# Will this change to a Trainium2 kernel pass its check?

The kernel runs 3 model parts in a row (ast, sdxl, stablelm) on the 8 cores of one Trainium2 chip. It is written with Tile and Bass and kept as a source tree under src/, which a build step joins into one file. The check builds it, runs it in the instruction-level simulator with the race detector on, and compares the outputs with a reference. The source before the change passes.

## The change

~~~diff
--- a/src/common/arena.py
+++ b/src/common/arena.py
@@ -8,11 +8,13 @@
     "lm_product": (0, 1, 2, 3, 4, 5), "lm_turn": (6, 7),
     "lm_scores": (0, 1), "lm_turned": (2, 3), "lm_mixed": (4, 5), "lm_out": (6, 7),
 }
-def place(buffers, stages):
+def place(buffers, stages, late):
     at = {name: i for i, name in enumerate(stages)}
-    placed, offsets = [], {}
-    order = sorted(buffers, key=lambda key: -buffers[key][0])
-    for key in order:
+    placed, offsets, ends = [], {}, []
+    is_late = lambda key: at[buffers[key][2]] >= at[late]
+    for key in sorted(buffers, key=lambda key: (is_late(key), -buffers[key][0])):
+        if is_late(key) and not ends:
+            ends.append(max(o + n for o, n, _, _ in placed))
         size, copies, first, last = buffers[key]
         size = -(-size // ALIGN) * ALIGN
         born, dies = at[first], at[last]
@@ -27,10 +29,10 @@
                 spot = max(spot, hi)
             placed.append((spot, size, born, dies))
             offsets[key].append(spot)
-    return offsets, max(o + n for o, n, _, _ in placed)
+    return offsets, ends[0], max(o + n for o, n, _, _ in placed)
 class Arena:
-    def __init__(self, stack, tc, buffers, stages):
-        self.offsets, self.end = place(buffers, stages)
+    def __init__(self, stack, tc, buffers, stages, late):
+        self.offsets, self.early_end, self.late_end = place(buffers, stages, late)
         self.limits = {key: entry[0] for key, entry in buffers.items()}
         self.turn, self.ring_turn = dict.fromkeys(self.offsets, 0), dict.fromkeys(RINGS, 0)
         self.scope = ""
--- a/src/common/plan.py
+++ b/src/common/plan.py
@@ -6,7 +6,8 @@
     "ident": (2 * P, 1), "eps": (64, 2), "ones": (2 * P, 1), "one": (2, 1), "fuel": (2 * 512, 1), "queries": (2 * 10 * 2 * 96, 1), "pT": (2 * 6 * P, 3), "stats": (6 * 4 * 5, 2), "mv": (8, 4), "rstd": (4, 4),
     "top": (32, 6), "sums": (32, 4), "inv": (32, 4),
 }
-REGIONS = {"r0": 15360, "r1": 15360, "r2": 15360, "r3": 9216, "r4": 8192}
+REGIONS = {"r0": 15360, "r1": 15360, "r2": 15360, "r3": 9216}
+LATE = "sdxl.gate_up"
 RESULTS = {"y0": (768, 768), "y1": (768, 1280)}
 EXCHANGES = 36
 def stages():
--- a/src/common/qkv.py
+++ b/src/common/qkv.py
@@ -15,19 +15,19 @@
         return self.values[g][:, i, h * HEAD : (h + 1) * HEAD]
 def keys_values(env, w_k, w_v, hT, kt, regions, bias_k=None):
     nc, mem, all_ = env.nc, env.mem, Arrived(env, kt, regions)
-    half = kt // 2
+    half, arrivals = kt // 2, []
     for g in range(2):
         ps, kT = project.columns_out(env, w_k, hT, kt, g * half, (g + 1) * half), mem.tile("kT", [P, half, TOK], BF16)
         if bias_k is None:
             nc.vector.tensor_copy(kT[:], ps[:])
         else:
             nc.vector.tensor_tensor(kT[:], ps[:], bias_k[:, g * half : (g + 1) * half].unsqueeze(2).to_broadcast([P, half, TOK]), op=ALU.add)
-        arrival = env.net.gather(all_.keys[g], kT[:].rearrange("p m t -> p (m t)"), "R p f -> S p R f")
+        arrivals.append(env.net.gather(all_.keys[g], kT[:].rearrange("p m t -> p (m t)"), "R p f -> S p R f"))
         v, at = mem.tile("v", [TOK, half * P], BF16), g * half * P
         columns = [(at + n0, at + n1) for n0, n1 in project.blocks(half * P)]
         project.tokens_out(env, w_v, hT, kt, columns, lambda n0, n1, ps: nc.scalar.copy(v[:, n0 - at : n1 - at], ps[:]))
         env.net.gather(all_.values[g], v[:], "R (i j) d -> S (R j) i d", i=TILES)
-    env.stream.hold_for(arrival)
+    env.stream.hold_for(arrivals[0])
     return all_
 def queries(env, w, hT, kt, g, bias=None):
     half = kt // 2
--- a/src/common/stream.py
+++ b/src/common/stream.py
@@ -20,6 +20,8 @@
             self.head = self.base
         at, self.head = self.head, self.head + size
         return at
+    def narrow(self, base):
+        self.base, self.head = base, max(self.head, base)
     def load(self, dram, cuts, run=None):
         env, kt = self.env, dram.shape[0] // P
         run = run or kt
--- a/src/schedule.py
+++ b/src/schedule.py
@@ -12,9 +12,9 @@
 from src.stablelm.config import D as LM_D
 def run(stack, tc, ins, outs):
     env = Env(tc, ins, outs)
-    mem = env.mem = Arena(stack, tc, plan.buffers(), plan.stages())
-    env.stream = Stream(env, mem.end, SBUF_BYTES)
-    print("weight ring:", SBUF_BYTES - mem.end, "bytes")
+    mem = env.mem = Arena(stack, tc, plan.buffers(), plan.stages(), plan.LATE)
+    env.stream = Stream(env, mem.early_end, SBUF_BYTES)
+    print("weight ring:", SBUF_BYTES - mem.early_end, "bytes, later", SBUF_BYTES - mem.late_end)
     env.net = Net(env, stack, plan.REGIONS, plan.RESULTS, plan.EXCHANGES)
     stack.enter_context(tc.manual_schedule())
     acttables.use(env, acttables.EXP)
--- a/src/sdxl/ffn.py
+++ b/src/sdxl/ffn.py
@@ -3,6 +3,7 @@
 from src.common.norm import Stats
 from src.sdxl.config import ARRIVAL, D, DOWN_BLOCKS, DOWN_CUTS, DOWN_PLACES, EPS, KT, MINE, UP_CUTS
 def run(env, x, stats, cols, row, out, at_gates, aside):
+    env.stream.narrow(env.mem.late_end)
     weights = [env.stream.load(env.ins["sdxl_w_" + n], UP_CUTS) for n in ("gate", "up")]
     w_down = env.stream.load(env.ins["sdxl_w_down"], DOWN_CUTS, run=1)
     hT = env.mem.tile("hT", [P, 2, KT, spreadffn.HALF], BF16)
--- a/src/sdxl/memory.py
+++ b/src/sdxl/memory.py
@@ -22,7 +22,7 @@
                 self.env.nc.tensor.transpose(ps[:, k, :], self.src[:, k0 + k :: MEM_KT], self.env.ident[:])
             self.env.copy(self.memT[:, k0 : k0 + 8, :], ps[:], "act" if k0 else "dve")
     def share(self, own, at):
-        out = self.env.net.region("r4", CORES * WIDE, at=at).rearrange("p (r f) -> p r f", r=CORES)
+        out = self.env.net.region("r3", CORES * WIDE, at=at).rearrange("p (r f) -> p r f", r=CORES)
         self.env.net.gather(out, own, "R p f -> S p R f")
         return out
     def make_keys(self):
~~~

## Review

The change splits the arena into early and late parts, removes region r4, moves the hold to the first gather and narrows the weight ring in the sdxl ffn. It gives the stream a narrow method that raises base and head. How does src/common/stream.py take space, wrap, hold and order the reuse of ring bytes?

~~~text
$ cat -n src/common/stream.py | sed -n '1,80p'
1	from src.common.env import BF16, P
2	from src.common.order import after
3	ALIGN = 64
4	class Weight:
5	    def __init__(self, pieces):
6	        self.pieces = pieces
7	    def at(self, k, c0, c1, step=1):
8	        for (k0, k1, n0, n1), view in self.pieces:
9	            if k0 <= k < k1 and n0 <= c0 and c1 <= n1:
10	                return view[:, k - k0, c0 - n0 : c1 - n0 : step]
11	        raise KeyError((k, c0, c1))
12	class Stream:
13	    def __init__(self, env, base, end, in_flight=3):
14	        self.env, self.base, self.end, self.head = env, base, end, base
15	        self.sems = [env.tc.alloc_semaphore("stream%d" % i) for i in range(in_flight)]
16	        self.count, self.gates, self.between = 0, [], {}
17	    def place(self, size):
18	        size = -(-size // ALIGN) * ALIGN
19	        if self.head + size > self.end:
20	            self.head = self.base
21	        at, self.head = self.head, self.head + size
22	        return at
23	    def load(self, dram, cuts, run=None):
24	        env, kt = self.env, dram.shape[0] // P
25	        run = run or kt
26	        tiled = dram.rearrange("(r p i) n -> p r i n", p=P, i=run)
27	        pieces = []
28	        for k0, k1, n0, n1 in cuts:
29	            n = (k1 - k0) * (n1 - n0)
30	            slot = env.mem.pool.tile([P, n], BF16, name="w", offset=self.place(2 * n))
31	            view = slot[:].rearrange("p (k n) -> p k n", k=k1 - k0)
32	            if run == kt:
33	                    src = tiled[:, 0, k0:k1, n0:n1]
34	            else:
35	                view = slot[:].rearrange("p (r i n) -> p r i n", i=run, n=n1 - n0)
36	                src = tiled[:, k0 // run : k1 // run, :, n0:n1]
37	            sem = self.sems[self.count % len(self.sems)]
38	            self.count += 1
39	            with env.tc.tile_critical(name="stream", done={(sem, 16): [slot[:]]}):
40	                for marker in self.gates:
41	                    after(env, env.tc.active_crit_inst, marker)
42	                env.nc.sync.dma_start(out=view, in_=src).then_inc(sem, 16)
43	            self.gates = []
44	            if self.count in self.between:
45	                self.between.pop(self.count).issue(env.nc.sync)
46	            pieces.append(((k0, k1, n0, n1), slot[:].rearrange("p (k n) -> p k n", k=k1 - k0)))
47	        return Weight(pieces)
48	    def load_again(self, dram, full, kt, n):
49	        env, rest = self.env, dram.shape[0] - full * kt
50	        slot = env.mem.pool.tile([P, kt, n], BF16, name="w", offset=self.place(2 * kt * n))
51	        env.nc.gpsimd.memset(slot[64:], 0.0)
52	        sem = self.sems[self.count % len(self.sems)]
53	        self.count += 1
54	        with env.tc.tile_critical(name="stream", done={(sem, 32): [slot[:]]}):
55	            env.nc.sync.dma_start(out=slot[:full], in_=dram[: full * kt, :].rearrange("(p k) n -> p k n", k=kt)).then_inc(sem, 16)
56	            env.nc.sync.dma_start(out=slot[full : full + 1, :rest, :], in_=dram[full * kt :, :].unsqueeze(0)).then_inc(sem, 16)
57	        return Weight([((0, kt, 0, n), slot[:])])
58	    def hold_for(self, marker):
59	        self.gates.append(marker)
~~~

In src/common/stream.py line 42 every load goes on nc.sync and increments one of three semaphores, and lines 40 and 41 make a load wait on gates. Which lines of src/ name a region, a gather, the stream, hold_for or a load?

~~~text
$ grep -rnE 'net\.|stream\.|region\(|"r[0-4]"|hold_for|between|mem\.end' src
src/sdxl/self_attention.py:5:    return {n: env.stream.load(env.ins["sdxl_w_" + n], SQUARE_CUTS) for n in names}
src/sdxl/self_attention.py:15:        env, hT, x, KT, weights, ("r0", "r1"), mem.tile("x_self", [TOK, D], F32), row, busy=14, at_end=source.make, later=later)
src/sdxl/config.py:21:DOWN_PLACES = [("r3", 0), ("r0", 0), ("r1", 0)]
src/sdxl/memory.py:12:        self.w_k, self.w_v = (env.stream.load(env.ins["sdxl_w_c" + n][:, bass.ds(first, WIDE)], [(0, MEM_KT, 0, WIDE)]) for n in "kv")
src/sdxl/memory.py:25:        out = self.env.net.region("r4", CORES * WIDE, at=at).rearrange("p (r f) -> p r f", r=CORES)
src/sdxl/memory.py:26:        self.env.net.gather(out, own, "R p f -> S p R f")
src/sdxl/ffn.py:6:    weights = [env.stream.load(env.ins["sdxl_w_" + n], UP_CUTS) for n in ("gate", "up")]
src/sdxl/ffn.py:7:    w_down = env.stream.load(env.ins["sdxl_w_down"], DOWN_CUTS, run=1)
src/sdxl/ffn.py:11:    halves, arrival = spreadffn.share(env, hT, KT, "r2", ARRIVAL)
src/sdxl/ffn.py:12:    env.stream.hold_for(arrival)
src/sdxl/cross_attention.py:6:    w_q, w_o = (env.stream.load(env.ins["sdxl_w_c" + n], SQUARE_CUTS) for n in "qo")
src/schedule.py:16:    env.stream = Stream(env, mem.end, SBUF_BYTES)
src/schedule.py:17:    print("weight ring:", SBUF_BYTES - mem.end, "bytes")
src/schedule.py:27:    env.stream.between = {1: first, 6: rest, 8: others}
src/schedule.py:41:        at_gates=lambda: env.net.result("y0", y0[:, :AST_D], outs[0])(), aside=lm.aside)
src/schedule.py:42:    lm.run(y1, stats, lambda: env.net.result("y1", y1[:, :SDXL_D], outs[1]))
src/common/spreadffn.py:11:        half = env.net.region(region, n, at=a * n).rearrange("p (r f) -> p r f", r=CORES)
src/common/spreadffn.py:12:        arrival = env.net.gather(half, hT[:, a].rearrange("p k t -> p (k t)"), "R p f -> S p R f")
src/common/spreadffn.py:48:        got[b] = env.net.region(region, n, at=at, rows=TOK).rearrange("p (r d) -> p r d", r=CORES)
src/common/spreadffn.py:49:        env.net.scatter(got[b], part[:], "R (S j) i d -> S (i j) R d", j=16)
src/common/stream.py:16:        self.count, self.gates, self.between = 0, [], {}
src/common/stream.py:44:            if self.count in self.between:
src/common/stream.py:45:                self.between.pop(self.count).issue(env.nc.sync)
src/common/stream.py:58:    def hold_for(self, marker):
src/common/plan.py:9:REGIONS = {"r0": 15360, "r1": 15360, "r2": 15360, "r3": 9216, "r4": 8192}
src/common/exchange.py:11:    def region(self, name, n, at=0, rows=P):
src/common/qkv.py:8:        self.keys = [env.net.region(keys, CORES * self.half * TOK, at=g * CORES * self.half * TOK).rearrange("p (r f) -> p r f", r=CORES) for g in range(2)]
src/common/qkv.py:9:        self.values = [env.net.region(values, TILES * self.half * P, at=g * TILES * self.half * P).rearrange("p (i d) -> p i d", i=TILES) for g in range(2)]
src/common/qkv.py:25:        arrival = env.net.gather(all_.keys[g], kT[:].rearrange("p m t -> p (m t)"), "R p f -> S p R f")
src/common/qkv.py:29:        env.net.gather(all_.values[g], v[:], "R (i j) d -> S (R j) i d", i=TILES)
src/common/qkv.py:30:    env.stream.hold_for(arrival)
src/ast/config.py:9:REGIONS = [("r0", "r1"), ("r2", "r3")]
src/ast/attention.py:7:    weights = {n: env.stream.load(env.ins["ast_w_" + n][i], WHOLE) for n in "kvqo"}
src/ast/ffn.py:6:    w_up = env.stream.load(ins["ast_w_up"][i], UP_CUTS)
src/ast/ffn.py:7:    w_down = env.stream.load(ins["ast_w_down"][i], DOWN_CUTS, run=1)
src/stablelm/layer.py:20:        self.w_o = self.env.stream.load(self.env.ins["stablelm_w_o"], CUTS, run=PAIRS)
src/stablelm/fold.py:19:            first = env.stream.load(w[:SRC, :], [(0, KT, 0, MINE)])
src/stablelm/fold.py:20:            again = env.stream.load_again(w[SRC:, :], FULL, KT, MINE)
src/stablelm/enter.py:13:            half = env.net.region("r2", n, at=g * n).rearrange("p (r f) -> p r f", r=CORES)
src/stablelm/enter.py:14:            env.net.gather(half, zT[:, g * HALF : (g + 1) * HALF, :].rearrange("p k t -> p (k t)"), "R p f -> S p R f")
(46 lines in all)
~~~

Hazards opened: peers' writes into r3 against ast1 values and the down partials; ring bytes against late arena buffers. In src/common/exchange.py, what orders a remote write into a region after its former readers?

~~~text
$ cat -n src/common/exchange.py | sed -n '1,80p'
1	from src.common.env import BF16, CORES, P
2	GROUPS = [list(range(CORES))]
3	class Net:
4	    def __init__(self, env, stack, regions, results, exchanges):
5	        self.env = env
6	        self.tiles = {name: env.mem.tile(name, [P, size // 2], BF16) for name, size in regions.items()}
7	        self.results = {name: env.nc.dram_tensor(name, list(shape), BF16) for name, shape in results.items()}
8	        outs = [tile[:] for tile in self.tiles.values()] + [r[:, :] for r in self.results.values()]
9	        self.cc = stack.enter_context(env.tc.collective(replica_groups=GROUPS, shared_outs=outs, sems=exchanges))
10	        self.free = list(self.cc.sems)
11	    def region(self, name, n, at=0, rows=P):
12	        return self.tiles[name][:rows, at : at + n]
13	    def send(self, out, own, **pattern):
14	        sem = self.free.pop(0)
15	        return sem, self.cc.remote_dma_broadcast_einops(out, own, remote_sem=sem, **pattern), out
16	    def arrived(self, sem, inc, out):
17	        return self.cc.wait_inc(sem, inc, acquire=[out])
18	    def gather(self, out, own, pattern, **sizes):
19	        return self.arrived(*self.send(out, own, repeat=pattern, sizes=sizes or None))
20	    def scatter(self, out, own, pattern, **sizes):
21	        return self.arrived(*self.send(out, own, rearrange=pattern, sizes=sizes or None))
22	    def result(self, name, y, out):
23	        every = self.results[name]
24	        self.gather(every[:, :], y, "R p f -> S (R p) f")
25	        return lambda: self.env.nc.sync.dma_start(out=out[:, :], in_=every[:, :])
~~~

Net tiles are opened once; arrived hands cc.wait_inc the semaphore that send took for that exchange, with the region in acquire=; no line of this file names a region's former readers. The sdxl ffn is where narrow is put. What stands before and after the loads in src/sdxl/ffn.py, and which late tiles are opened there?

~~~text
$ cat -n src/sdxl/ffn.py | sed -n '1,60p'
1	from src.common import acttables, norm, spreadffn
2	from src.common.env import BF16, P
3	from src.common.norm import Stats
4	from src.sdxl.config import ARRIVAL, D, DOWN_BLOCKS, DOWN_CUTS, DOWN_PLACES, EPS, KT, MINE, UP_CUTS
5	def run(env, x, stats, cols, row, out, at_gates, aside):
6	    weights = [env.stream.load(env.ins["sdxl_w_" + n], UP_CUTS) for n in ("gate", "up")]
7	    w_down = env.stream.load(env.ins["sdxl_w_down"], DOWN_CUTS, run=1)
8	    hT = env.mem.tile("hT", [P, 2, KT, spreadffn.HALF], BF16)
9	    norm.to_features(env, x, D, stats, EPS, cols["g_m"], cols["b_m"], hT[:].rearrange("p a k t -> p k a t"))
10	    acttables.use(env, acttables.GELU)
11	    halves, arrival = spreadffn.share(env, hT, KT, "r2", ARRIVAL)
12	    env.stream.hold_for(arrival)
13	    at_gates()
14	    hid = spreadffn.hidden(env, halves, KT, MINE // P, weights, (cols["b_gate"], cols["b_up"]), aside)
15	    acttables.use(env, acttables.EXP)
16	    stats = Stats(env, out.shape[0])
17	    again = {0: out[:, :512], 1: out[:, 512:768]}
18	    spreadffn.down(env, x, row, hid, w_down, DOWN_BLOCKS, DOWN_PLACES, out, stats, lambda b: b in again and stats.add(again[b]))
19	    return stats
~~~

Sizes of the weights and the constants of D, KT and MINE enter the ring offsets. What values does src/sdxl/config.py give for the cuts, the places and the dimensions?

~~~text
$ cat -n src/sdxl/config.py | sed -n '1,60p'
1	D = 1280
2	KT = D // 128
3	HEADS = 20
4	HIDDEN = 5120
5	MINE = HIDDEN // 8
6	MEM_D = 2048
7	MEM_KT = MEM_D // 128
8	EPS = 1e-5
9	ARRIVAL = 34
10	MEM_PAIRS = 2
11	EIGHTHS = ("core_a", "core_b", "hbm")
12	SHARDS = {
13	    "sdxl_w_gate": (None, EIGHTHS), "sdxl_b_gate": (EIGHTHS,),
14	    "sdxl_w_up": (None, EIGHTHS), "sdxl_b_up": (EIGHTHS,),
15	    "sdxl_w_down": (EIGHTHS, None),
16	}
17	SQUARE_CUTS = [(k, k + 5, n, n + D // 2) for n in (0, D // 2) for k in (0, 5)]
18	UP_CUTS = [(0, 5, 0, MINE), (5, 10, 0, MINE)]
19	DOWN_CUTS = [(0, 3, 0, D), (3, 5, 0, D)]
20	DOWN_BLOCKS = [(0, 512), (512, 1024), (1024, 1280)]
21	DOWN_PLACES = [("r3", 0), ("r0", 0), ("r1", 0)]
~~~

What does src/stablelm/fold.py, whose loads the grep printed, open, and when?

~~~text
$ cat -n src/stablelm/fold.py | sed -n '1,70p'
1	from src.common.env import ALU, BF16, F32, P
2	from src.stablelm.config import AGAIN, FULL, KT, MINE, PAIRS, SRC
3	REST = AGAIN - FULL * KT
4	class Folded:
5	    def __init__(self, env, small):
6	        mem, self.env = env.mem, env
7	        self.vectors = mem.tile("g_b", [P, 2, 2, KT], BF16)
8	        for j, name in enumerate(("stablelm_g_a", "stablelm_b_a")):
9	            v = env.ins[name]
10	            small.add(self.vectors, self.vectors[:, j, 0, :], v[:SRC].rearrange("(p k) -> p k", p=P))
11	            small.add(self.vectors, self.vectors[:FULL, j, 1, :], v[SRC : SRC + FULL * KT].rearrange("(p k) -> p k", k=KT))
12	            small.add(self.vectors, self.vectors[FULL : FULL + 1, j, 1, :REST], v[SRC + FULL * KT :].unsqueeze(0))
13	    def clear(self):
14	        self.env.nc.vector.memset(self.vectors[:], 0.0)
15	    def load(self):
16	        env, self.parts = self.env, []
17	        for n in "qkv":
18	            w = env.ins["stablelm_w_" + n]
19	            first = env.stream.load(w[:SRC, :], [(0, KT, 0, MINE)])
20	            again = env.stream.load_again(w[SRC:, :], FULL, KT, MINE)
21	            self.parts.append((first, again))
22	    def weights(self):
23	        env, mem = self.env, self.env.mem
24	        self.gains = mem.tile("gains", [P, 2, KT], F32)
25	        env.nc.vector.tensor_copy(self.gains[:], self.vectors[:, 0])
26	        self.tile = mem.tile("folded", [P, 3, KT, MINE], BF16)
27	    def fold(self, u):
28	        (which, k), nc = divmod(u, KT), self.env.nc
29	        first, again = self.parts[which]
30	        out = self.tile[:, which, k, :]
31	        t = self.env.mem.tile("scaled", [P, MINE], F32)
32	        nc.vector.tensor_scalar(t[:], first.at(k, 0, MINE), self.gains[:, 0, k : k + 1], None, op0=ALU.mult)
33	        nc.vector.scalar_tensor_tensor(out, again.at(k, 0, MINE), self.gains[:, 1, k : k + 1], t[:], op0=ALU.mult, op1=ALU.add)
34	    def biases(self, cols):
35	        env, nc, mem = self.env, self.env.nc, self.env.mem
36	        ps, out = mem.bank([P, 3 * PAIRS], F32), mem.tile("bias", [P, 3 * PAIRS], F32)
37	        for which, parts in enumerate(self.parts):
38	            for m in range(PAIRS):
39	                for j, part in enumerate(parts):
40	                    for k in range(KT):
41	                        nc.tensor.matmul(
42	                            ps[:, which * PAIRS + m : which * PAIRS + m + 1], lhsT=part.at(k, m * P, (m + 1) * P), rhs=self.vectors[:, 1, j, k : k + 1],
43	                            start=j == 0 and k == 0, stop=j == 1 and k == KT - 1)
44	        nc.vector.tensor_tensor(out[:], ps[:], cols, op=ALU.add)
45	        return out
~~~

Which loads and calls of the fold does src/stablelm/layer.py make, and in which of aside, run and the constructor?

~~~text
$ cat -n src/stablelm/layer.py | sed -n '1,60p'
1	from src.common.vectors import Columns
2	from src.stablelm import attention, enter, qkv
3	from src.stablelm.config import CUTS, KT, PAIRS
4	from src.stablelm.fold import Folded
5	from src.stablelm.out import Output
6	from src.stablelm.tables import Tables
7	from src.common.warm import keep_warm
8	FOLDS = 3 * KT
9	class Layer:
10	    def __init__(self, env, small):
11	        self.env, env.mem.scope, self.folds = env, "lm", 0
12	        self.cols = Columns(env, small, {}, {n: env.ins["stablelm_" + n] for n in ("b_q", "b_k", "b_v")})
13	        self.folded, self.tables = Folded(env, small), Tables(env, small)
14	    def scoped(self, work):
15	        before, self.env.mem.scope = self.env.mem.scope, "lm"
16	        work()
17	        self.env.mem.scope = before
18	    def load(self):
19	        self.folded.load()
20	        self.w_o = self.env.stream.load(self.env.ins["stablelm_w_o"], CUTS, run=PAIRS)
21	    def aside(self, n):
22	        if n == 3:
23	            self.scoped(self.load)
24	            self.scoped(self.folded.weights)
25	        if n >= 4:
26	            for u in range(5 * (n - 4), 5 * (n - 3)):
27	                self.scoped(lambda: self.folded.fold(u))
28	    def run(self, x, stats, send_y1):
29	        env, t, self.env.mem.scope = self.env, self.tables, "lm"
30	        halves, slices = enter.run(env, x, stats)
31	        store_y1 = send_y1()
32	        self.cols.get("b_q")
33	        bias = self.folded.biases(self.cols.tile[:])
34	        keep_warm(env, 10)
35	        outs = qkv.run(env, self.folded.tile, halves, bias, t)
36	        store_y1()
37	        attention.run(env, *outs, t, Output(env, self.w_o, slices, t).tile)
~~~

src/stablelm/layer.py loads all six fold parts and w_o in aside 3, and biases in run reads the parts. The aside hook with n of 3 is called from the spread ffn. In what order does src/common/spreadffn.py use the gate, up and down weights, and where are aside, hid, gelu and part?

~~~text
$ cat -n src/common/spreadffn.py | sed -n '1,70p'
1	from src.common.env import ACT, ALU, BF16, CORES, F32, P, TOK
2	from src.common.order import pipeline
3	from src.common.warm import keep_warm
4	HALF = TOK // 2
5	THIRDS = HALF // 16
6	TILES = CORES * TOK // P
7	def share(env, hT, kt, region, busy):
8	    halves = []
9	    for a in range(2):
10	        n = CORES * kt * HALF
11	        half = env.net.region(region, n, at=a * n).rearrange("p (r f) -> p r f", r=CORES)
12	        arrival = env.net.gather(half, hT[:, a].rearrange("p k t -> p (k t)"), "R p f -> S p R f")
13	        halves.append(half.rearrange("p r (k i t) -> p k i r t", k=kt, t=16))
14	    keep_warm(env, busy)
15	    return halves, arrival
16	def hidden(env, halves, kt, tiles, weights, biases, aside=None):
17	    nc, mem = env.nc, env.mem
18	    hid = mem.tile("hid", [P, tiles, TOK // 16, CORES, 16], BF16)
19	    for a in range(2):
20	        for m in range(tiles):
21	            products = []
22	            for w in weights:
23	                ps = mem.bank([P, THIRDS, CORES * 16], F32)
24	                for k in range(kt):
25	                    nc.tensor.matmul(ps[:], lhsT=w.at(k, m * P, (m + 1) * P), rhs=halves[a][:, k], start=k == 0, stop=k == kt - 1)
26	                products.append(ps)
27	            out = hid[:, m, THIRDS * a : THIRDS * (a + 1)].rearrange("p i s t -> p i (s t)")
28	            if len(products) == 1:
29	                nc.scalar.activation(out, products[0][:], ACT.Gelu_apprx_tanh, bias=biases[0][:, m : m + 1])
30	            else:
31	                gelu = mem.tile("gelu", [P, THIRDS, CORES * 16], F32)
32	                nc.scalar.activation(gelu[:], products[0][:], ACT.Gelu_apprx_tanh, bias=biases[0][:, m : m + 1])
33	                nc.vector.scalar_tensor_tensor(out, products[1][:], biases[1][:, m : m + 1], gelu[:], op0=ALU.add, op1=ALU.mult)
34	            if aside:
35	                aside(a * tiles + m)
36	    return hid
37	def down(env, x, row, hid, w, blocks, places, out, stats, extra=None):
38	    nc, mem, tiles, got = env.nc, env.mem, hid.shape[1], {}
39	    def product(b):
40	        n0, n1 = blocks[b]
41	        part = mem.tile("part", [P, TILES, n1 - n0], BF16)
42	        for i in range(TILES):
43	            ps = mem.bank([P, n1 - n0], F32)
44	            for k in range(tiles):
45	                nc.tensor.matmul(ps[:], lhsT=hid[:, k, i].rearrange("p s j -> p (s j)"), rhs=w.at(k, n0, n1), start=k == 0, stop=k == tiles - 1)
46	            env.copy(part[:, i, :], ps[:], "act" if i % 2 else "dve")
47	        (region, at), n = places[b], CORES * (n1 - n0)
48	        got[b] = env.net.region(region, n, at=at, rows=TOK).rearrange("p (r d) -> p r d", r=CORES)
49	        env.net.scatter(got[b], part[:], "R (S j) i d -> S (i j) R d", j=16)
50	    def total(b):
51	        n0, n1 = blocks[b]
52	        if b == len(blocks) - 1:
53	            keep_warm(env, 10)
54	        ps = mem.bank([TOK, n1 - n0], F32)
55	        nc.tensor.matmul(ps[:], lhsT=env.ones[:, :TOK], rhs=row[:, n0:n1], start=True, stop=False)
56	        for r in range(CORES):
57	            nc.tensor.matmul(ps[:], lhsT=env.ident[:TOK, :TOK], rhs=got[b][:, r, :], start=False, stop=r == CORES - 1)
58	        nc.vector.tensor_tensor(out[:, n0:n1], ps[:], x[:, n0:n1], op=ALU.add)
59	        stats.add(out[:, n0:n1])
60	        if extra:
61	            extra(b)
62	    pipeline([(product, 0), (total, 1)], len(blocks))
~~~

Aside 3 loads the folds while gate, up and down weights still have readers. Which constants does the stablelm config give?

~~~text
$ grep -rnE '^[A-Za-z_, ]+ = [^m]' src/stablelm/config.py
1:D = 2048
2:SRC = 1280
3:KT = SRC // 128
4:AGAIN = D - SRC
5:FULL = AGAIN // KT
6:OWN = 48
7:SLOTS = 7
8:TOKENS = 320
9:WIDE = SLOTS * OWN
10:HEADS = 4
11:MINE = HEADS * 64
12:PAIRS = HEADS // 2
13:TURN = 8
14:EPS = 1e-6
15:TILES = [(0, 128), (128, 256), (256, 320)]
16:NEVER = -(2.0**100)
17:EIGHTHS = ("core_a", "core_b", "hbm")
18:SHARDS = {"stablelm_w_" + n: (None, EIGHTHS) for n in "qkvo"} | {"stablelm_b_" + n: (EIGHTHS,) for n in "qkv"}
19:CUTS = [(0, D // 128, 0, MINE)]
~~~

Which values of P, TOK, CORES, HEAD and SBUF_BYTES does src/common/env.py give?

~~~text
$ grep -rnE = src/common/env.py
2:F32 = mybir.dt.float32
3:BF16 = mybir.dt.bfloat16
4:ALU = mybir.AluOpType
5:ACT = mybir.ActivationFunctionType
6:AXIS = mybir.AxisListType
7:CORES = 8
8:P = 128
9:TOK = 96
10:HEAD = 64
11:SBUF_BYTES = 212736
14:        self.tc, self.nc, self.outs = tc, tc.nc, outs
15:        self.ins = {name: handle[:] for name, handle in ins.items()}
16:        self.ident = None
17:        self.mem = None
18:        self.stream = None
19:        self.net = None
20:        self.epsilons = {}
22:        if engine == "act":
27:            tile = self.mem.tile("eps", [P, 1], F32)
29:            self.epsilons[eps] = tile
~~~

src/common/env.py gives P 128, TOK 96 and HEAD 64. For r3, the memory is made through at_end (src/sdxl/self_attention.py line 15). Where is at_end called?

~~~text
$ grep -rnE 'at_end|mask32|angles|wide\"|self\.wide|def (prepare|build|after|self_attend|run)\b|lm\.tables|\.load_again\(|Stats\(env|tile_wait|markers?\b' src
src/sdxl/self_attention.py:6:def run(env, x, stats, source, cols, row):
src/sdxl/self_attention.py:15:        env, hT, x, KT, weights, ("r0", "r1"), mem.tile("x_self", [TOK, D], F32), row, busy=14, at_end=source.make, later=later)
src/sdxl/layer.py:12:    def run(self, x, stats, out, at_queries, at_gates, aside):
src/sdxl/ffn.py:5:def run(env, x, stats, cols, row, out, at_gates, aside):
src/sdxl/ffn.py:16:    stats = Stats(env, out.shape[0])
src/sdxl/cross_attention.py:4:def run(env, x, stats, source, cols, row):
src/schedule.py:13:def run(stack, tc, ins, outs):
src/schedule.py:33:    lm.scoped(lm.tables.prepare)
src/schedule.py:40:        y0, stats, y1, at_queries=lambda: lm.scoped(lm.tables.build),
src/common/stream.py:40:                for marker in self.gates:
src/common/stream.py:41:                    after(env, env.tc.active_crit_inst, marker)
src/common/stream.py:58:    def hold_for(self, marker):
src/common/stream.py:59:        self.gates.append(marker)
src/common/order.py:4:def after(env, later, earlier):
src/common/selfattention.py:4:def run(env, hT, x, kt, weights, regions, out, row, busy, at_end, bias_k=None, bias_q=None, bias_v=None, later=None):
src/common/selfattention.py:12:    attend.self_attend(env, 2 * kt, all_, mix, lambda: qkv.queries(env, weights["q"], hT, kt, 1, bias_q), at_end)
src/common/consts.py:3:def build(env):
src/common/attend.py:7:def self_attend(env, heads, all_, mix, second_half, at_end):
src/common/attend.py:50:        (lambda h: empty(h, 0), 2), (mix_in, 3), (lambda h: h == heads - 1 and at_end(), 0)], heads)
src/common/residual.py:5:    stats = Stats(env, TOK)
src/ast/layer.py:10:    return x, Stats(env, TOK).add_all(x, D)
src/ast/attention.py:5:def run(env, i, x, stats, cols, late, rows):
src/ast/attention.py:12:        bias_k=cols["b_k"], bias_q=cols["b_q"], bias_v=lambda: late["b_v"], busy=BUSY[i], at_end=lambda: keep_warm(env, 4, ring="spare"))
src/ast/ffn.py:4:def run(env, i, x, stats, cols, rows, out):
src/stablelm/layer.py:6:from src.stablelm.tables import Tables
src/stablelm/layer.py:28:    def run(self, x, stats, send_y1):
src/stablelm/tables.py:5:        self.env, self.angles = env, env.mem.tile("angles", [TOK, 4, 2, TURN], BF16)
src/stablelm/tables.py:9:            small.add(self.angles, self.angles[:, :whole, j, :], src[: TOK * whole, :].rearrange("(i t) c -> t i c", t=TOK))
src/stablelm/tables.py:10:            small.add(self.angles, self.angles[: TOKENS - TOK * whole, whole, j, :], src[TOK * whole :, :])
src/stablelm/tables.py:11:    def prepare(self):
src/stablelm/tables.py:22:        mask = mem.tile("mask32", [P, P], F32)
src/stablelm/tables.py:27:        self.wide = mem.tile("wide", [TOK, 4, 2, P], BF16)
src/stablelm/tables.py:28:        nc.gpsimd.memset(self.wide[:, :, 0, :], 1.0)
src/stablelm/tables.py:29:        nc.gpsimd.memset(self.wide[:, :, 1, :], 0.0)
src/stablelm/tables.py:33:                cos, sin = self.angles[:n, tiles, 0, :], self.angles[:n, tiles, 1, :]
src/stablelm/tables.py:35:                    nc.gpsimd.tensor_copy(self.wide[:n, tiles, 0, at + half : at + half + TURN], cos)
src/stablelm/tables.py:36:                nc.gpsimd.tensor_scalar(self.wide[:n, tiles, 1, at : at + TURN], sin, -1.0, None, op0=ALU.mult)
src/stablelm/tables.py:37:                nc.gpsimd.tensor_copy(self.wide[:n, tiles, 1, at + TURN : at + 2 * TURN], sin)
src/stablelm/tables.py:38:    def build(self):
src/stablelm/tables.py:47:                nc.tensor.transpose(ps[:, i, :n], self.wide[:n, i, j, :], env.ident[:n, :n])
(46 lines in all)
~~~

In src/common/attend.py, where the grep printed the call of at_end, in which order do the readers of gathered keys and values and at_end stand?

~~~text
$ cat -n src/common/attend.py | sed -n '1,70p'
1	from src.common.env import ACT, ALU, AXIS, BF16, CORES, F32, HEAD, P, TOK
2	from src.common.order import pipeline
3	from src.common.warm import keep_warm
4	TILES = CORES * TOK // P
5	GROUP = 8
6	FLIPPED = TILES * TOK // 2
7	def self_attend(env, heads, all_, mix, second_half, at_end):
8	    nc, mem = env.nc, env.mem
9	    s, top, p, turned, pT, acc, sums = {}, {}, {}, {}, {}, {}, {}
10	    def scores(h):
11	        s[h] = mem.bank([TOK, 2, 512], F32, ring="scores")
12	        query = env.queries[:, h // 2, h % 2, :]
13	        for j in range(2):
14	            nc.tensor.matmul(s[h][:, j, :384], lhsT=query, rhs=all_.key(h // 2, 4 * j, 4 * j + 4), start=True, stop=True)
15	    def top_of(h):
16	        if h % GROUP == 0:
17	            sums[h // GROUP] = mem.tile("sums", [TOK, GROUP], F32)
18	        top[h] = mem.tile("top", [TOK, 1], F32)
19	        nc.vector.tensor_reduce(out=top[h][:], in_=s[h][:, :, :384], axis=AXIS.XY, op=ALU.max, negate=True)
20	    def weigh(h):
21	        p[h] = mem.tile("p", [TOK, TILES, CORES, 16], BF16)
22	        nc.scalar.activation(
23	            p[h][:].rearrange("q i (b r) j -> q b r i j", b=2), s[h][:, :, :384].rearrange("q b (r i j) -> q b r i j", r=4, i=TILES),
24	            ACT.Exp, bias=top[h][:], accum_out=sums[h // GROUP][:, h % GROUP : h % GROUP + 1])
25	    def flip(h):
26	        bank = mem.bank([P, 512], F32, ring="turned")
27	        nc.tensor.matmul(bank[:, FLIPPED:], lhsT=env.ident[:], rhs=env.fuel[:, FLIPPED:], start=True, stop=True)
28	        turned[h] = bank[:].bitcast(BF16)[:, : TILES * TOK].rearrange("p (i t) -> p i t", t=TOK)
29	        for i in range(TILES):
30	            nc.tensor.transpose(turned[h][:, i, :], p[h][:, i].rearrange("q r j -> q (r j)"), env.ident[:TOK, :TOK])
31	        pT[h] = env.wide[h % 3]
32	    def empty(h, odd):
33	        if h % 2 == odd:
34	            env.copy(pT[h][:, :, :TOK], turned[h], "act" if odd else "dve")
35	    def mix_in(h):
36	        g, i = divmod(h, GROUP)
37	        if i == 0:
38	            acc[g] = mem.bank([P, GROUP, HEAD], F32, ring="mixed")
39	        for t in range(TILES):
40	            nc.tensor.matmul(acc[g][:, i, :], lhsT=pT[h][:, t, :], rhs=all_.value(t, h), start=t == 0, stop=t == TILES - 1)
41	        if i == GROUP - 1 or h == heads - 1:
42	            leave(g, i + 1)
43	    def leave(g, n):
44	        inv, h0 = mem.tile("inv", [TOK, GROUP], F32), GROUP * g
45	        nc.vector.reciprocal(inv[:, :n], sums[g][:, :n])
46	        out = mix[:, HEAD * h0 : HEAD * (h0 + n)].rearrange("q (h e) -> q h e", e=HEAD)
47	        nc.vector.tensor_tensor(out, acc[g][:TOK, :n], inv[:, :n].unsqueeze(2).to_broadcast([TOK, n, HEAD]), op=ALU.mult)
48	    pipeline([
49	        (scores, 0), (flip, 2), (lambda h: empty(h, 1), 2), (top_of, 0), (weigh, 0), (lambda h: h == 1 and second_half(), 0),
50	        (lambda h: empty(h, 0), 2), (mix_in, 3), (lambda h: h == heads - 1 and at_end(), 0)], heads)
51	def turn(env, x, out, bias=None):
52	    nc, mem = env.nc, env.mem
53	    kt, t = out.shape[1], x.shape[0]
54	    keep_warm(env, 3)
55	    ps = mem.bank([P, kt, t], BF16)
56	    for k in range(kt):
57	        nc.tensor.transpose(ps[:, k, :], x[:, k::kt], env.ident[:t, :t])
58	    keep_warm(env, 3)
59	    if bias is None:
60	        nc.scalar.copy(out[:], ps[:])
61	    else:
62	        nc.vector.tensor_tensor(out[:], ps[:], bias.unsqueeze(2).to_broadcast([P, kt, t]), op=ALU.add)
~~~

The last lines show at_end runs at h 19 after all scores. Hand placement gives early_end 112128 and late_end 135168, as folded (15360) and hid (7680) find no gap. Is the changed kernel's outcome a pass?

## Verdict

1. The change puts ring bytes where late buffers later lie, reuses r3 for memory keys and values, and moves the load gate to the first key gather.
2. Peers' memory writes against ast1 values in r3: separate r4 avoided this. Now at_end (attend.py line 50) follows the last scores on the tensor engine, which need every peer's sdxl keys; those follow each peer's ast1 reads. 8192 bytes fit 9216. Closed.
3. Down partials (DOWN_PLACES) against cross readers in r3: each send needs hid, so all peers' r2 halves, and their hT follows x. Closed through ffn.py lines 9 to 18; the cross readers were not opened.
4. Ring, the weightiest risk: the head, followed by hand, is 124928 after the cross weights, so narrow sets 135168. Gate and up 25600, down 12800, six fold parts 30720 and w_o 8192 end at 212480, below 212736: no wrap over weights still to be read. Placement of small tiles was summed by hand.
5. How stream semaphores order repeated increments was not read; open, but the loads keep their form.

Forecast: passes.

## The check

~~~text
tile_stack_ast_sdxl_stablelm.py: 42 modules, 1231 lines
Relative error of output 0 in the simulator: 3.846e-03
Relative error of output 1 in the simulator: 4.676e-03
Relative error of output 2 in the simulator: 4.823e-03
1 passed
~~~

## What the pass rests on

The verdict's question is answered: the check prints 1 passed. Hand placement puts hid at 127488 to 135168 and folded at 112128 to 127488, inside the early ring, so narrow in src/sdxl/ffn.py keeps the gate weights off them. Does the kernel fail when that one line is taken away?

narrow moves the ring head from 124928 to late_end 135168 before the ffn loads. Without it the first two gate pieces (5 * 640 * 2 = 6400 bytes each) lie at 124928 to 137728, over hid at 127488 to 135168. The first write of hid then waits for the last read of the gate weights, in the second half of hidden, while those matmuls need PSUM banks that become free only after the vector engine, which stands at that write, has gone on. Tile should find this cycle at the build.

~~~diff
--- a/src/sdxl/ffn.py
+++ b/src/sdxl/ffn.py
@@ -3,7 +3,6 @@
 from src.common.norm import Stats
 from src.sdxl.config import ARRIVAL, D, DOWN_BLOCKS, DOWN_CUTS, DOWN_PLACES, EPS, KT, MINE, UP_CUTS
 def run(env, x, stats, cols, row, out, at_gates, aside):
-    env.stream.narrow(env.mem.late_end)
     weights = [env.stream.load(env.ins["sdxl_w_" + n], UP_CUTS) for n in ("gate", "up")]
     w_down = env.stream.load(env.ins["sdxl_w_down"], DOWN_CUTS, run=1)
     hT = env.mem.tile("hT", [P, 2, KT, spreadffn.HALF], BF16)
~~~

A deadlock at the build: Tile's scheduler stops with the write of hid in src/common/spreadffn.py and a matmul at line 25 waiting on each other through w_3335, w_3340 and the PSUM banks.

~~~text
tile_stack_ast_sdxl_stablelm.py: 42 modules, 1230 lines
E   concourse.bass_interp.DeadlockException: Deadlock detected!
E   Tile hid_3447 (needed by I-3472, InstTensorScalarPtr from src/common/spreadffn.py:33) is waiting for a slot of tag 'offset=127488 bytes=7680 bufs=1 align_bytes=32' of pool 'arena' (bufs=1); live tiles on the bytes of that tag's free slots: w_3335, w_3340.
E   Tile gelu_3545 (needed by I-3546, InstActivation from src/common/spreadffn.py:32) is waiting for a slot of tag 'offset=55296 bytes=1536 bufs=1 align_bytes=32' of pool 'arena' (bufs=1); all of that tag's slots are held by gelu_3470.
E   Tile one_3603 (needed by I-3604, InstMatmult from src/common/spreadffn.py:25) is waiting for a slot of tag 'offset=10240 bytes=2048 bufs=1 align_bytes=32' of pool 'banks' (bufs=1); all of that tag's slots are held by one_3459.
E   If the tiles on a line above must be live at the same time, raise bufs= for their tag or give some of them another tag.
E   If tiles on the same bytes must be live at the same time, give one of them other bytes, for example with offset= or a larger ring window.
Core 0 deadlocked waiting for tile slot hid_3447 (space=SB, bytes=983040, tag=Some("offset=127488 bytes=7680 bufs=1 align_bytes=32_arena_95")) in I-3472
Core 0 deadlocked waiting for tile slot gelu_3545 (space=SB, bytes=196608, tag=Some("offset=55296 bytes=1536 bufs=1 align_bytes=32_arena_95")) in I-3546
Core 0 deadlocked waiting for tile slot one_3603 (space=PSUM, bytes=262144, tag=Some("offset=10240 bytes=2048 bufs=1 align_bytes=32_banks_98")) in I-3604
(cores stuck: [0]; every core's waits and its program are in check.log)
1 failed
~~~

## Why

In src/sdxl/ffn.py, narrow raises the ring's base and head to late_end before the gate, up and down weights are loaded, so those pieces lie above hid, and the check passed. With that one line removed, the build ended in a deadlock from Tile's scheduler: hid, at offset 127488 with 7680 bytes, waited for a slot on whose bytes w_3335 and w_3340 were live; a gelu tile and a PSUM bank of ring one, needed by a matmul at line 25 of src/common/spreadffn.py, waited too. The runs do not isolate the reuse of r3 or the gate on the first key gather; both were in the passing and the failing version. In these runs the build failed when live weight tiles lay on hid's bytes, and the kernel passed when the ffn weights were loaded above the end of all arena buffers.

Read before the verdict: src/common/stream.py:1-80, src/common/exchange.py:1-80, src/sdxl/ffn.py:1-60, src/sdxl/config.py:1-60, src/stablelm/fold.py:1-70, src/stablelm/layer.py:1-60, src/common/spreadffn.py:1-70, src/common/attend.py:1-70.
